# Will this change to a Trainium2 kernel pass its check?

The kernel runs 3 model parts in a row (aimv2, helium, llama1b) on the 8 cores of one Trainium2 chip. It is written with Tile and Bass and kept as a source tree under src/, which a build step joins into one file. The check builds it, runs it in the instruction-level simulator with the race detector on, and compares the outputs with a reference. The source before the change passes.

## The change

~~~diff
--- a/src/aimv2/loads.py
+++ b/src/aimv2/loads.py
@@ -25,6 +25,8 @@
     W.load("consts", table[:, rest], part=A["consts"][:, rest], key="consts")
 def fourth(nc, A, W, ins):
     down = ins["aimv2_w_down"]
-    W.load("a_wd", down[0:256, :].rearrange("(m p) n -> p m n", p=128), part=A["a_wd"][:, 0:2, :], key=("a_wd", 0))
-    W.load("a_wd", down[256:352, :], part=A["a_wd"][0:96, 2, :], key=("a_wd", 1))
+    for c in range(2):
+        cols = slice(512 * c, 512 * c + 512)
+        W.load("a_wd", down[0:256, cols].rearrange("(m p) n -> p m n", p=128), part=A["a_wd"][:, 0:2, cols], key=("a_wd", c))
+    W.load("a_wd", down[256:352, :], part=A["a_wd"][0:96, 2, :], key=("a_wd", 2))
 
--- a/src/aimv2/output.py
+++ b/src/aimv2/output.py
@@ -19,8 +19,6 @@
     out = A.f32(bank)[:, 0:256]
     for k in range(4):
         last = pe.group(nc, out[:, k * 64:(k + 1) * 64], ((A["a_wo"][:, h, 4 * g + k::8], A["a_mixS"][:, h, :]) for h in range(8)))
-        if g == k == 0:
-            A.ready["a_mixS", 0] = (L.pe, L.pe.up(last))
     n = L.pe.up(last)
     L.pe.hold(nc.vector, n)
     L.act.hold(nc.vector, at)
--- a/src/aimv2/stages.py
+++ b/src/aimv2/stages.py
@@ -23,15 +23,22 @@
 def output(K):
     with K.section("helium_twice") as (nc, A, L, W, R):
         angles.twice(nc, A, L, W)
+    with K.section("quiet_loads") as (nc, A, L, W, R):
+        W.depth = 2
+        h_loads.raw(nc, A, W, K.ins, "q")
+        loads.fourth(nc, A, W, K.ins)
+        for name in ("k", "v"):
+            h_loads.raw(nc, A, W, K.ins, name)
+        h_loads.output(nc, A, W, K.ins)
+        l_loads.cache(nc, A, W, K.ins, "K")
+        l_loads.weights(nc, A, W, K.ins)
+        l_loads.side(nc, A, W, K.ins, "v")
+        l_loads.cache(nc, A, W, K.ins, "V")
     K.warm(16)
     with K.section("aimv2_output") as (nc, A, L, W, R):
         n = projection.residual(nc, A, L, W, R)
         for g in range(2):
             s = projection.project(nc, A, L, R, g, n)
-            if g == 0:
-                L.pe.hold(nc.sync, A.ready["a_mixS", 0][1])
-                for name in ("q", "k"):
-                    h_loads.raw(nc, A, W, K.ins, name)
         pe.warm(nc, A, L, 2)
         n = projection.factor(nc, A, L, R, A["a_sq"], A["a_rs"][:, :], s, 1024, config.EPS)
         for h in range(2):
@@ -60,11 +67,6 @@
     with K.section("aimv2_up0") as (nc, A, L, W, R):
         for h, m in ((0, 0), (0, 1), (0, 2), (1, 0)):
             hidden.up(nc, A, L, R, h, m)
-            if (h, m) == (0, 0):
-                L.pe.hold(nc.sync, L.pe.n)
-                loads.fourth(nc, A, W, K.ins)
-                h_loads.raw(nc, A, W, K.ins, "v")
-                h_loads.output(nc, A, W, K.ins)
         L.ends(A, pe="a_wg a_wu a_hmT0 a_hmT1", act="a_sil0 a_sil1", dve="a_sil1 a_hid1")
 def second_up(K):
     with K.section("aimv2_up1") as (nc, A, L, W, R):
@@ -74,14 +76,15 @@
         nc.scalar.preload_act_table_set(norms.TABLES)
         for p in range(2):
             s = closing.reduce(nc, A, L, R, 0, p)
-            if p == 0:
-                L.pe.hold(nc.sync, L.pe.n)
-                l_loads.cache(nc, A, W, K.ins, "K")
         pe.warm(nc, A, L, 5)
         closing.norm(nc, A, L, R, 0, s)
         L.ends(A, pe="a_wg a_wu a_hmT1 a_rp00 a_rp01 a_sq0 ones consts", act="a_sil1 a_y0 a_sq0 a_rs0 eps",
                dve="a_y0 a_rs0 a_x1")
     K.X.move(K.A["a_uT0"][:, :, :, :], K.A["a_u0"][:, :, :], repeat="R p k t -> S p R k t")
+def last_loads(K):
+    with K.section("last_loads") as (nc, A, L, W, R):
+        l_loads.side(nc, A, W, K.ins, "k")
+        l_loads.output(nc, A, W, K.ins)
 def close(K):
     with K.section("aimv2_close") as (nc, A, L, W, R):
         for p in range(2):
--- a/src/common/stream.py
+++ b/src/common/stream.py
@@ -1,18 +1,22 @@
 class Stream:
     def __init__(self, nc, A, lanes):
         self.nc, self.A, self.lanes = nc, A, lanes
-        self.at, self.ticket, self.past = 0, {}, set()
+        self.at, self.ticket, self.past, self.sent, self.depth = 0, {}, set(), [], len(lanes.loads)
     def open(self):
         self.past |= set(self.ticket)
-        self.ticket = {}
+        self.ticket, self.sent = {}, []
     def load(self, name, src, part=None, key=None, queue=None):
         engine = queue or self.nc.sync
         lane = self.lanes.loads[self.at % len(self.lanes.loads)]
         self.at += 1
         if lane.n:
             lane.hold(engine, lane.n)
+        if len(self.sent) >= self.depth:
+            before, n = self.sent[-self.depth]
+            before.hold(engine, n)
         dst = self.A[name][:] if part is None else part
         lane.up(engine.dma_start(out=dst, in_=src), 16)
+        self.sent.append((lane, lane.n))
         self.ticket[key or name] = (lane, lane.n)
         lane.last(self.A[name])
     def hold(self, engine, *keys):
--- a/src/helium/fold.py
+++ b/src/helium/fold.py
@@ -1,5 +1,5 @@
 from concourse import mybir
-from src.helium import config
+from src.helium import config, loads
 ALU = mybir.AluOpType
 PAIRS = {"q": ("h_wq", "h_fq"), "k": ("h_wk", "h_fk"), "v": ("h_wv", "h_fv")}
 def gains(nc, A, L, W):
@@ -10,7 +10,7 @@
 def chunks(nc, A, L, W, name, ks):
     raw, out = PAIRS[name]
     w, g, first = A[raw], A["h_g"][:, 0 if name == "q" else 1, :, :], {}
-    W.hold(nc.vector, raw)
+    W.hold(nc.vector, *loads.keys(name))
     for k in ks:
         first[k] = L.dve.up(nc.vector.tensor_scalar(out=A[out][:, k, :], in0=w[:, 0, k, :], scalar1=g[:, 0, k:k + 1], scalar2=None,
                                                     op0=ALU.mult))
--- a/src/helium/loads.py
+++ b/src/helium/loads.py
@@ -3,10 +3,16 @@
     for c, name in enumerate(("helium_cos", "helium_sin")):
         W.load("h_cs", ins[name][:, :].rearrange("(i p) e -> p i e", p=128), part=A["h_cs"][:, c, :, :], key=("h_cs", c))
 def raw(nc, A, W, ins, name):
-    W.load("h_w" + name, ins["helium_w_" + name][:, :].rearrange("(c p k) m -> p c (k m)", c=2, k=8),
-           part=A["h_w" + name][:, :, :, :].rearrange("p c k m -> p c (k m)"))
+    parts = 2 if name == "q" else 1
+    for c in range(2):
+        for h in range(parts):
+            ks = slice(8 // parts * h, 8 // parts * (h + 1))
+            W.load("h_w" + name, ins["helium_w_" + name][c * 1024:(c + 1) * 1024, :].rearrange("(p k) m -> p k m", k=8)[:, ks, :],
+                   part=A["h_w" + name][:, c, ks, :], key=("h_w" + name, c, h))
+def keys(name):
+    return [("h_w" + name, c, h) for c in range(2) for h in range(2 if name == "q" else 1)]
 def output(nc, A, W, ins):
     w = ins["helium_w_o"][:, :].rearrange("(j p) n -> p j n", p=128)
-    for c in range(2):
-        W.load("h_wo", w[:, 8 * c:8 * c + 8, :], part=A["h_wo"][:, 8 * c:8 * c + 8, :], key=("h_wo", c))
+    for c in range(4):
+        W.load("h_wo", w[:, 4 * c:4 * c + 4, :], part=A["h_wo"][:, 4 * c:4 * c + 4, :], key=("h_wo", c))
 
--- a/src/helium/stages.py
+++ b/src/helium/stages.py
@@ -1,7 +1,6 @@
 from src.helium import attend as attention
 from src.helium import output as projection
 from src.helium import qkv, rope
-from src.llama1b import loads as l_loads
 def project(K, p):
     with K.section(f"helium_qkv{p}") as (nc, A, L, W, R):
         for first in (0, 2):
@@ -23,12 +22,6 @@
 def mix(K, i):
     with K.section(f"helium_mix{i}") as (nc, A, L, W, R):
         attention.mix(nc, A, L, R, i, attention.turn(nc, A, L, R, i, 0), i == 0)
-        if i == 0:
-            L.dve.hold(nc.sync, L.dve.n)
-            for which in ("k", "v"):
-                l_loads.side(nc, A, W, K.ins, which)
-            l_loads.weights(nc, A, W, K.ins)
-            l_loads.cache(nc, A, W, K.ins, "V")
         L.ends(A, pe=f"h_p{i} h_v h_pT{i} consts", act=f"h_pT{i}", dve=f"h_pT{i}")
     if i == 0:
         K.X.move(K.A["h_scoutA"][:, :, :, :], K.A["h_scout"][:, :, :], repeat="R p h t -> S p R h t")
--- a/src/llama1b/cache.py
+++ b/src/llama1b/cache.py
@@ -9,16 +9,16 @@
         L.pool.up(nc.gpsimd.tensor_copy(out=A["l_cos"][:, c, :], in_=A["l_cs"][:, 0, :]))
         L.pool.up(nc.gpsimd.tensor_scalar_mul(A["l_sin"][:, c, :], A["l_cs"][:, 1, :], 1.0 if c else -1.0))
     L.pool.last(A["l_cs"], A["l_cos"], A["l_sin"])
-def merge(nc, A, L, which):
+def merge(nc, A, L, W, which):
+    W.hold(nc.vector, "l_w" + which)
     at = 256 if which == "k" else 320
-    evac.copy(nc, L, "act", A["l_w"][:, :, at:at + 64], A["l_w" + which][:, :, :])
-    L.act.last(A["l_w"], A["l_w" + which])
-def pairs(nc, A, L, W, which, c, on):
-    lane = L.dve if on == "dve" else L.act
-    W.hold(nc.vector if on == "dve" else nc.scalar, "l_" + which)
-    for two in range(2):
-        evac.copy(nc, L, on, A[f"l_{which}2"][:, 4 * c:4 * c + 4, :, two, :], A["l_" + which][:, 8 * c + two:8 * c + 8:2, :, :])
-    lane.last(A["l_" + which], A[f"l_{which}2"])
+    L.dve.up(nc.vector.tensor_copy(out=A["l_w"][:, :, at:at + 64], in_=A["l_w" + which][:, :, :]))
+    L.dve.last(A["l_w"], A["l_w" + which])
+def pairs(nc, A, L, W, which, c):
+    W.hold(nc.vector, ("l_" + which, 2 * c), ("l_" + which, 2 * c + 1))
+    src = A["l_" + which][:, 8 * c:8 * c + 8, :, :].rearrange("p (a two) j e -> p a two j e", two=2)
+    L.dve.up(nc.vector.tensor_copy(out=A[f"l_{which}2"][:, 4 * c:4 * c + 4, :, :, :].rearrange("p a j two e -> p a two j e"), in_=src))
+    L.dve.last(A["l_" + which], A[f"l_{which}2"])
 def turn(nc, A, L, R, a, on, at):
     L.dve.hold(nc.tensor, at)
     bank = R.take(nc.tensor)
--- a/src/llama1b/loads.py
+++ b/src/llama1b/loads.py
@@ -3,13 +3,21 @@
     for c, name in enumerate(("llama1b_cos", "llama1b_sin")):
         W.load("l_cs", ins[name][0:1, :].to_broadcast((16, 32)), part=A["l_cs"][:, c, :], key=("l_cs", c))
 def cache(nc, A, W, ins, which):
-    W.load("l_" + which, ins[f"llama1b_{which.lower()}_past"][:, 0, :, :].rearrange("b (p j) e -> p b j e", j=4))
+    src = ins[f"llama1b_{which.lower()}_past"][:, 0, :, :].rearrange("b (p j) e -> p b j e", j=4)
+    for c in range(4):
+        part = slice(4 * c, 4 * c + 4)
+        W.load("l_" + which, src[:, part, :, :], part=A["l_" + which][:, part, :, :], key=("l_" + which, c))
 def weights(nc, A, W, ins):
     for n in range(2):
-        W.load("l_w", ins["llama1b_w_q"][:, :].rearrange("(r q n) m -> q n r m", r=8, n=2)[:, n, :, :], part=A["l_w"][:, n::2, 0:256], key=("l_w", n))
+        for c in range(2):
+            W.load("l_w", ins["llama1b_w_q"][:, :].rearrange("(r q n) m -> q n r m", r=8, n=2)[:, n, 4 * c:4 * c + 4, :],
+                   part=A["l_w"][:, 8 * c + n:8 * c + 8:2, 0:256], key=("l_w", n, c))
 def side(nc, A, W, ins, which):
     W.load("l_w" + which, ins["llama1b_w_" + which][:, :].rearrange("(r q n) m -> q r (n m)", r=8, n=2),
            part=A["l_w" + which][:, :, :].rearrange("q (r n) m -> q r (n m)", n=2))
 def output(nc, A, W, ins):
-    W.load("l_wo", ins["llama1b_w_o"][:, :].rearrange("(a p) n -> p a n", p=128))
+    w = ins["llama1b_w_o"][:, :].rearrange("(a p) n -> p a n", p=128)
+    for c in range(4):
+        cols = slice(512 * c, 512 * c + 512)
+        W.load("l_wo", w[:, :, cols], part=A["l_wo"][:, :, cols], key=("l_wo", c))
 
--- a/src/llama1b/stages.py
+++ b/src/llama1b/stages.py
@@ -7,28 +7,22 @@
 def constants(K):
     with K.section("llama1b_constants") as (nc, A, L, W, R):
         cache.constants(nc, A, L)
-def pairs(K):
+def pairs(K, which):
     with K.section("llama1b_pairs") as (nc, A, L, W, R):
         for c in range(2):
-            cache.pairs(nc, A, L, W, "K", c, "act")
+            cache.pairs(nc, A, L, W, which, c)
 def keys(K, which):
     with K.section("llama1b_keys") as (nc, A, L, W, R):
         for a in which:
             cache.turn(nc, A, L, R, a, "act", 0)
-def values(K):
-    with K.section("llama1b_values") as (nc, A, L, W, R):
-        for c in range(2):
-            cache.pairs(nc, A, L, W, "V", c, "dve")
 def merge(K):
     with K.section("llama1b_merge") as (nc, A, L, W, R):
         cache.angles(nc, A, L, W)
         for which in ("k", "v"):
-            cache.merge(nc, A, L, which)
+            cache.merge(nc, A, L, W, which)
 def gain(K):
     with K.section("llama1b_gain") as (nc, A, L, W, R):
         projections.gain(nc, A, L)
-        L.dve.hold(nc.sync, 1)
-        loads.output(nc, A, W, K.ins)
 def project(K):
     with K.section("llama1b_project") as (nc, A, L, W, R):
         rope.turn(nc, A, L, R, *projections.run(nc, A, L, R))
--- a/src/schedule.py
+++ b/src/schedule.py
@@ -15,10 +15,12 @@
         aimv2.down(K, 0, 0)
         aimv2.down(K, 0, 1)
         aimv2.second_up(K)
+        aimv2.last_loads(K)
         aimv2.down(K, 1, 0)
         aimv2.down(K, 1, 1)
         helium.project(K, 0)
         helium.turn(K, 0)
+        llama.pairs(K, "K")
         aimv2.rows(K, 0)
         aimv2.close(K)
         helium.scores(K, 0)
@@ -26,7 +28,6 @@
         helium.mix(K, 0)
         aimv2.rows(K, 1)
         llama.merge(K)
-        llama.pairs(K)
         K.warm(14)
         helium.scout(K)
         helium.send(K, 0)
@@ -51,7 +52,7 @@
         llama.divide(K)
         helium.mix(K, 2)
         K.warm(3)
-        llama.values(K)
+        llama.pairs(K, "V")
         llama.mix(K)
         store(K, outs[0][:, :].rearrange("(i p) n -> p i n", p=128), K.A["a_y0A"][:, :, :])
         store_block(K, outs, 0)
~~~

## Review

The diff moves many W.load calls into the section quiet_loads, ahead of aimv2_output, and drops several engine holds. The first question is where the tiles those loads fill are placed in memory, and which other files name them (a_wd, the h_w tiles, the l_ tiles); a_mixS, named in a dropped hold, is looked up too.

~~~text
$ grep -rnE '\b(a_wd|h_wq|h_wk|h_wv|h_wo|l_K|l_V|l_w|l_wk|l_wv|l_wo|l_K2|l_V2|a_mixS)\b|loads\b.*=|\.ready\b' src
src/aimv2/stages.py:22:    K.X.move(K.A["a_mixS"][:, :, :], K.A["a_mixT"][:, :], rearrange="R e (S t) -> S e R t", sizes=dict(R=8, S=8, t=64))
src/aimv2/stages.py:32:                L.pe.hold(nc.sync, A.ready["a_mixS", 0][1])
src/aimv2/stages.py:40:        L.ends(A, pe="a_wo a_mixS a_sq ones consts", act="a_xrT a_x1 a_sq a_rs eps", dve="a_xrT a_x1 a_xg a_g a_rs")
src/aimv2/stages.py:57:        L.ends(A, pe=f"a_wd a_hid{h}")
src/aimv2/config.py:9:    ("a_wo", (128, 8, 1024), BF), ("a_wg", (128, 8, 352), BF), ("a_wu", (128, 8, 352), BF), ("a_wd", (128, 3, 1024), BF),
src/aimv2/config.py:13:    ("a_mixT", (128, 512), BF), ("a_mixS", (128, 8, 64), BF),
src/aimv2/output.py:21:        last = pe.group(nc, out[:, k * 64:(k + 1) * 64], ((A["a_wo"][:, h, 4 * g + k::8], A["a_mixS"][:, h, :]) for h in range(8)))
src/aimv2/output.py:23:            A.ready["a_mixS", 0] = (L.pe, L.pe.up(last))
src/aimv2/mlp.py:30:                            ((A["a_wd"][0:w, m, k::8], A[f"a_hid{h}"][0:w, m, :]) for m, (_, w) in enumerate(config.F_CHUNKS)))
src/aimv2/loads.py:28:    W.load("a_wd", down[0:256, :].rearrange("(m p) n -> p m n", p=128), part=A["a_wd"][:, 0:2, :], key=("a_wd", 0))
src/aimv2/loads.py:29:    W.load("a_wd", down[256:352, :], part=A["a_wd"][0:96, 2, :], key=("a_wd", 1))
src/aimv2/attend.py:4:        lane, n = A.ready[part]
src/aimv2/attend.py:29:    L.act.hold(nc.tensor, A.ready["a_v", 1][1])
src/aimv2/qkv.py:25:    A.ready[TO[name], h] = (lane, n)
src/common/kit.py:4:RECEIVED = ("a_mixS", "a_hmT0", "a_hmT1", "a_rp00", "a_rp01", "a_rp10", "a_rp11", "a_uT0", "a_uT1", "a_y0A", "h_x20", "h_x21", "h_scoutA", "h_x3A",
src/common/kit.py:29:            self.A.ready.clear()
src/common/arena.py:11:        self.nc, self.end, self.t, self.ready = nc, BASE, {}, {}
src/common/lanes.py:19:        self.loads = [Lane(self, f"load{i}") for i in range(loads)]
src/common/layout.py:3:     ("a_sil0", "a_sil1", "a_hid0", "a_hid1", "l_K2", "l_V", "l_w")),
src/common/layout.py:6:    (("a_wo",), ("l_KT", "l_wo")),
src/common/layout.py:7:    (("h_wq", "h_wk", "h_wv"),
src/common/layout.py:8:     ("h_qb", "h_t2", "h_qr", "h_p0", "h_p1", "h_p2", "l_wk", "l_pT", "l_dg", "l_vx", "l_M", "l_kn", "l_a", "l_b")),
src/common/layout.py:9:    (("l_K",), ("h_pT1", "h_pT2", "l_p")),
src/common/layout.py:10:    (("a_wg", "a_wu", "a_wd"), ("l_V2", "l_yp", "l_qk", "l_v"), ("l_y2",)),
src/llama1b/mix.py:20:        pairs = [(A["l_V2"][:, a, j, :, :].rearrange("p two e -> p (two e)"), A["l_pT"][:, j, cols]) for j in range(4)]
src/llama1b/mix.py:29:    L.pe.last(A["l_p"], A["l_V2"], A["l_pT"], A["l_vx"], A["l_dg"], A["consts"])
src/llama1b/config.py:6:    ("l_w", (128, 16, 384), BF), ("l_wk", (128, 16, 64), BF), ("l_wv", (128, 16, 64), BF), ("l_wo", (128, 2, 2048), BF),
src/llama1b/config.py:8:    ("l_K", (128, 16, 4, 64), BF), ("l_V", (128, 16, 4, 64), BF), ("l_K2", (128, 8, 4, 2, 64), BF), ("l_V2", (128, 8, 4, 2, 64), BF),
src/llama1b/output.py:7:        c = L.pe.up(pe.group(nc, out, ((A["l_M"][:, g, :], A["l_wo"][:, g, cols]) for g in range(2))))
src/llama1b/output.py:11:    L.pe.last(A["l_M"], A["l_wo"])
src/llama1b/project.py:22:    q = L.pe.up(pe.group(nc, A.f32(bank)[0:16, 0:384], ((A["l_h"][:, j, :], A["l_w"][:, j, :]) for j in range(16))))
src/llama1b/project.py:23:    L.ends(A, pe="l_h l_w l_s16 l_ones", act="l_rs eps")
src/llama1b/cache.py:14:    evac.copy(nc, L, "act", A["l_w"][:, :, at:at + 64], A["l_w" + which][:, :, :])
src/llama1b/cache.py:15:    L.act.last(A["l_w"], A["l_w" + which])
src/llama1b/cache.py:27:                        [A["l_K2"][:, a, j, :, :].rearrange("p two e -> p (two e)") for j in range(4)], consts.get(A, "ident")))
src/llama1b/cache.py:33:    L.pe.last(A["l_K2"], A["consts"])
src/llama1b/loads.py:9:        W.load("l_w", ins["llama1b_w_q"][:, :].rearrange("(r q n) m -> q n r m", r=8, n=2)[:, n, :, :], part=A["l_w"][:, n::2, 0:256], key=("l_w", n))
src/llama1b/loads.py:11:    W.load("l_w" + which, ins["llama1b_w_" + which][:, :].rearrange("(r q n) m -> q r (n m)", r=8, n=2),
src/llama1b/loads.py:12:           part=A["l_w" + which][:, :, :].rearrange("q (r n) m -> q r (n m)", n=2))
src/llama1b/loads.py:14:    W.load("l_wo", ins["llama1b_w_o"][:, :].rearrange("(a p) n -> p a n", p=128))
(47 lines in all)
~~~

The grep showed that src/common/layout.py places most of these tiles in shared groups: l_V and l_w after the a_sil and a_hid tiles, l_wk opposite h_wq, h_wk and h_wv. What do the full groups say of l_K2, l_V2, l_wv, h_wo and l_wo?

~~~text
$ cat -n src/common/layout.py | sed -n '1,60p'
1	REGIONS = (
2	    (("a_x", "a_hs", "a_hT", "a_wq", "a_wk", "a_wv", "a_qT", "a_kT", "a_v", "a_mixT"),
3	     ("a_sil0", "a_sil1", "a_hid0", "a_hid1", "l_K2", "l_V", "l_w")),
4	    (("a_p",), ("a_yp00", "a_yp01"), ("a_rows0",)),
5	    (("a_pT",), ("a_yp10", "a_yp11"), ("a_rows1",)),
6	    (("a_wo",), ("l_KT", "l_wo")),
7	    (("h_wq", "h_wk", "h_wv"),
8	     ("h_qb", "h_t2", "h_qr", "h_p0", "h_p1", "h_p2", "l_wk", "l_pT", "l_dg", "l_vx", "l_M", "l_kn", "l_a", "l_b")),
9	    (("l_K",), ("h_pT1", "h_pT2", "l_p")),
10	    (("a_wg", "a_wu", "a_wd"), ("l_V2", "l_yp", "l_qk", "l_v"), ("l_y2",)),
11	)
~~~

Layout lines 2-10 put l_K2, l_V and l_w opposite the a_x to a_mixT group, l_wk opposite h_wq, h_wk and h_wv, l_wo in the group after a_wo, and l_V2 after a_wd; l_wv and h_wo are not listed. How do the kit and its sections, named in the first grep, take tiles?

~~~text
$ cat -n src/common/kit.py | sed -n '1,75p'
1	from contextlib import contextmanager
2	from concourse.mybir import EngineType as E
3	from src.common import arena, consts, exchange, lanes, pe, ring, stream
4	RECEIVED = ("a_mixS", "a_hmT0", "a_hmT1", "a_rp00", "a_rp01", "a_rp10", "a_rp11", "a_uT0", "a_uT1", "a_y0A", "h_x20", "h_x21", "h_scoutA", "h_x3A",
5	            "h_mixA0", "h_mixA1", "h_mixA2", "h_y1A0", "h_y1A1", "h_y1A2", "l_rp")
6	class Kit:
7	    def __init__(self, tc, ins, tables):
8	        self.tc, self.nc, self.ins = tc, tc.nc, ins
9	        self.A = arena.Arena(self.nc)
10	        self.A.plan(*tables)
11	        self.table = self.nc.inline_tensor(consts.table(), "consts")
12	        self.L = lanes.Lanes(tc, 12)
13	        self.W, self.R = stream.Stream(self.nc, self.A, self.L), ring.Ring(self.A, range(7))
14	        self.X, self.pid = None, None
15	    @contextmanager
16	    def exchanges(self):
17	        ordered = {E.PE, E.Activation, E.DVE, E.Pool}
18	        self.nc.gpsimd.memset(self.A["l_rp"][:, :], 0.0)
19	        with self.tc.manual_schedule(engines=ordered), exchange.opened(self.tc, [self.A[n][:] for n in RECEIVED], 24) as self.X:
20	            yield
21	    def warm(self, count):
22	        with self.section("warm") as (nc, A, L, W, R):
23	            pe.warm(nc, A, L, count)
24	    @contextmanager
25	    def section(self, name):
26	        with self.L.section(name):
27	            self.W.open()
28	            self.R.open()
29	            self.A.ready.clear()
30	            yield self.nc, self.A, self.L, self.W, self.R
~~~

The file src/common/arena.py, also named in the first grep, holds BASE and the tile table. How does it place a group?

~~~text
$ cat -n src/common/arena.py | sed -n '1,70p'
1	from src.common import layout
2	from src.common.dtypes import BF, F32
3	BASE = 16512
4	def width(shape, dtype):
5	    n = 2 if dtype == BF else 4
6	    for s in shape[1:]:
7	        n *= s
8	    return (n + 31) // 32 * 32
9	class Arena:
10	    def __init__(self, nc):
11	        self.nc, self.end, self.t, self.ready = nc, BASE, {}, {}
12	        self.banks = [nc.alloc_psum_tensor(f"bank{i}", (128, 512), F32) for i in range(8)]
13	    def place(self, name, shape, dtype=BF):
14	        t = self.nc.alloc_sbuf_tensor_at(name, tuple(shape), dtype, offset=self.end)
15	        self.end += width(shape, dtype)
16	        self.t[name] = t
17	        return t
18	    def plan(self, *tables):
19	        todo = {name: (shape, dtype) for table in tables for name, shape, dtype in table}
20	        for generations in layout.REGIONS:
21	            start = top = self.end
22	            for names in generations:
23	                self.end = start
24	                for name in names:
25	                    self.place(name, *todo.pop(name))
26	                top = max(top, self.end)
27	            self.end = top
28	        for name, (shape, dtype) in todo.items():
29	            self.place(name, shape, dtype)
30	    def __getitem__(self, name):
31	        return self.t[name]
32	    def f32(self, b):
33	        return self.banks[b][:, :]
34	    def bf16(self, b):
35	        return self.banks[b][:, :].bitcast(BF)
~~~

Arena lines 18-29 place each generation of a region at the same start offset with no release of its own, and kit line 17 lists PE, Activation, DVE and Pool, which line 19 passes to manual_schedule as its engines. What do the lanes and their section, used at kit lines 12 and 26, do with Lane.up, hold, last and ends?

~~~text
$ cat -n src/common/lanes.py | sed -n '1,60p'
1	from contextlib import contextmanager
2	class Lane:
3	    def __init__(self, home, name):
4	        self.home, self.sem, self.n, self.seen = home, home.tc.alloc_semaphore(name), 0, {}
5	    def up(self, ins, by=1):
6	        ins.then_inc(self.sem, by)
7	        self.n += by
8	        return self.n
9	    def hold(self, engine, n):
10	        if n > self.seen.get(engine.engine, 0):
11	            engine.wait_ge(self.sem, n)
12	            self.seen[engine.engine] = n
13	    def last(self, *tensors):
14	        self.home.done.setdefault((self.sem, self.n), []).extend(t[:] for t in tensors)
15	class Lanes:
16	    def __init__(self, tc, loads):
17	        self.tc, self.done = tc, None
18	        self.pe, self.act, self.dve, self.pool = (Lane(self, n) for n in ("pe", "act", "dve", "pool"))
19	        self.loads = [Lane(self, f"load{i}") for i in range(loads)]
20	    def ends(self, A, **names):
21	        for lane, text in names.items():
22	            getattr(self, lane).last(*(A[name] for name in text.split()))
23	    @contextmanager
24	    def section(self, name):
25	        lanes = [self.pe, self.act, self.dve, self.pool, *self.loads]
26	        for lane in lanes:
27	            lane.n, lane.seen = 0, {}
28	        self.done = {}
29	        with self.tc.tile_critical(name=name, done=self.done):
30	            yield
31	            for lane in lanes:
32	                if lane.n:
33	                    self.done.setdefault((lane.sem, lane.n), [])
34	        self.done = None
~~~

Lanes lines 25-34 set every count to 0 at a section, wrap it in tile_critical and give it done, a table of (semaphore, count) with tensors; lines 9-12 drop repeated waits. Layout lines 2-3 put the early l_V and l_w in the region of a_mixT, so: what do the sections around the hunks of src/aimv2/stages.py read, and when?

~~~text
$ cat -n src/aimv2/stages.py | sed -n '1,80p'
1	from src.aimv2 import close as closing
2	from src.aimv2 import config, front, loads
3	from src.aimv2 import mlp as hidden
4	from src.aimv2 import output as projection
5	from src.common import norms, pe
6	from src.helium import angles, fold
7	from src.helium import loads as h_loads
8	from src.llama1b import loads as l_loads
9	def attention(K):
10	    with K.section("aimv2_attention") as (nc, A, L, W, R):
11	        nc.scalar.preload_act_table_set(norms.TABLES)
12	        loads.first(nc, A, W, K.ins, K.table)
13	        norms.constants(nc, A, L)
14	        loads.output(nc, A, W, K.ins, 0)
15	        K.pid = nc.sync.partition_id()
16	        loads.second(nc, A, W, K.ins, K.pid)
17	        loads.output(nc, A, W, K.ins, 1)
18	        loads.third(nc, A, W, K.ins, K.table)
19	        h_loads.small(nc, A, W, K.ins)
20	        l_loads.small(nc, A, W, K.ins)
21	        front.run(nc, A, L, W, R)
22	    K.X.move(K.A["a_mixS"][:, :, :], K.A["a_mixT"][:, :], rearrange="R e (S t) -> S e R t", sizes=dict(R=8, S=8, t=64))
23	def output(K):
24	    with K.section("helium_twice") as (nc, A, L, W, R):
25	        angles.twice(nc, A, L, W)
26	    K.warm(16)
27	    with K.section("aimv2_output") as (nc, A, L, W, R):
28	        n = projection.residual(nc, A, L, W, R)
29	        for g in range(2):
30	            s = projection.project(nc, A, L, R, g, n)
31	            if g == 0:
32	                L.pe.hold(nc.sync, A.ready["a_mixS", 0][1])
33	                for name in ("q", "k"):
34	                    h_loads.raw(nc, A, W, K.ins, name)
35	        pe.warm(nc, A, L, 2)
36	        n = projection.factor(nc, A, L, R, A["a_sq"], A["a_rs"][:, :], s, 1024, config.EPS)
37	        for h in range(2):
38	            projection.spread(nc, A, L, h, n)
39	        nc.scalar.preload_act_table_set("silu_and_others")
40	        L.ends(A, pe="a_wo a_mixS a_sq ones consts", act="a_xrT a_x1 a_sq a_rs eps", dve="a_xrT a_x1 a_xg a_g a_rs")
41	    for h in range(2):
42	        K.X.move(K.A[f"a_hmT{h}"][:, :, :, :], K.A[f"a_hm{h}"][:, :, :], repeat="R p k t -> S p R k t")
43	    with K.section("helium_fold_q") as (nc, A, L, W, R):
44	        fold.gains(nc, A, L, W)
45	        fold.chunks(nc, A, L, W, "q", range(8))
46	        L.ends(A, dve="h_g2 h_g")
47	        angles.turn(nc, A, L, R)
48	        pe.warm(nc, A, L, 28)
49	def send(K, h, p):
50	    K.X.move(K.A[f"a_rp{h}{p}"][:, :, :, :], K.A[f"a_yp{h}{p}"][:, :, :, :].rearrange("p s k t -> p (s k t)"),
51	             rearrange="R p (S k t) -> S p R k t", sizes=dict(R=8, S=8, k=4, t=32))
52	def down(K, h, p):
53	    with K.section(f"aimv2_down{h}{p}") as (nc, A, L, W, R):
54	        hidden.down(nc, A, L, R, h, p, 0)
55	        if h == 0:
56	            fold.chunks(nc, A, L, W, "k", range(4 * p, 4 * p + 4))
57	        L.ends(A, pe=f"a_wd a_hid{h}")
58	    send(K, h, p)
59	def first_up(K):
60	    with K.section("aimv2_up0") as (nc, A, L, W, R):
61	        for h, m in ((0, 0), (0, 1), (0, 2), (1, 0)):
62	            hidden.up(nc, A, L, R, h, m)
63	            if (h, m) == (0, 0):
64	                L.pe.hold(nc.sync, L.pe.n)
65	                loads.fourth(nc, A, W, K.ins)
66	                h_loads.raw(nc, A, W, K.ins, "v")
67	                h_loads.output(nc, A, W, K.ins)
68	        L.ends(A, pe="a_wg a_wu a_hmT0 a_hmT1", act="a_sil0 a_sil1", dve="a_sil1 a_hid1")
69	def second_up(K):
70	    with K.section("aimv2_up1") as (nc, A, L, W, R):
71	        for m in (1, 2):
72	            hidden.up(nc, A, L, R, 1, m)
73	            fold.chunks(nc, A, L, W, "v", range(4 * m - 4, 4 * m))
74	        nc.scalar.preload_act_table_set(norms.TABLES)
75	        for p in range(2):
76	            s = closing.reduce(nc, A, L, R, 0, p)
77	            if p == 0:
78	                L.pe.hold(nc.sync, L.pe.n)
79	                l_loads.cache(nc, A, W, K.ins, "K")
80	        pe.warm(nc, A, L, 5)
~~~

Stages line 22 moves a_mixT out at the end of attention; the fold calls at lines 45, 56 and 73 stand in fold_q, down0 and up1, and last_loads comes after all three. l_V and l_w now load soon after the line 22 move: how does the move from src/common/exchange.py, imported at kit line 3, register its reads, engine and completion?

~~~text
$ grep -rnE . src/common/exchange.py
1:from contextlib import contextmanager
2:from concourse.mybir import EngineType as E
3:from concourse.replica_groups import get_cc_xor_peer_info
4:GROUPS = [list(range(8))]
5:NODE = 128
6:class Exchange:
7:    def __init__(self, tc, handle):
8:        self.tc, self.handle, self.used = tc, handle, 0
9:    def slot(self):
10:        self.used += 1
11:        return self.handle.sems[self.used - 1]
12:    def move(self, out, src, **pattern):
13:        sem = self.slot()
14:        inc = self.handle.remote_dma_broadcast_einops(out, src, remote_sem=sem, **pattern)
15:        self.handle.wait_inc(sem, inc, acquire=[out])
16:    def to_first(self, out, pairs):
17:        sem, total = self.slot(), sum(bin(peer(r, r).peer_dma_mask).count("1") * len(pairs(r)) for r in range(8))
18:        for arm in self.tc.SwitchCoreId([E.Pool], n=NODE):
19:            rank = arm.logical % 8
20:            to = peer(arm.logical, rank)
21:            for dst, src in pairs(rank):
22:                self.handle.remote_dma(dst, src, remote_sem=sem, pid=to.peer_pid, routing_id=to.peer_routing_id,
23:                                       dma_engine_mask=to.peer_dma_mask)
24:            if rank == 0:
25:                self.handle.wait_inc(sem, total, acquire=[out])
26:def peer(core, distance):
27:    return get_cc_xor_peer_info(core, distance)
28:@contextmanager
29:def opened(tc, outs, count):
30:    with tc.collective(replica_groups=GROUPS, shared_outs=outs, sems=count) as handle:
31:        yield Exchange(tc, handle)
~~~

Exchange lines 12-15 show a move issuing a remote broadcast with a remote semaphore and a wait_inc with acquire=[out]; whether the source a_mixT is held until the send has read it, those lines do not show. What do the library and docs say of the source of a remote send and of tile_critical with done?

~~~text
$ grep -rnE 'def tile_critical|def remote_dma|def wait_inc|done\b.*(sem|critical)|critical.*(clear|reset|release|done|barrier|dma)|manual_schedule.*(order|engine)' docs
(library or docs, not printed)
~~~

The grep pointed to docs/trainium-docs/programming-models/02-tile.md lines 118-160 on critical sections, without and with done; the send source was not yet explained. The question from Lanes line 29 is which tensors a consumer waits for.

~~~text
$ cat -n docs/trainium-docs/programming-models/02-tile.md | sed -n '116,182p'
(library or docs, not printed)
~~~

Lines 153-157 of the page say that with done an instruction of the body waits for work that precedes it on the tensors it accesses; that tensors put on common bytes by alloc_sbuf_tensor_at, with different names, are ordered as one tensor at a body's edges and outside bodies, unless the kernel built the SBTensorHandle itself; and that a listed semaphore's count at entry is added to the body's own wait_ge. Keys such as l_K, (h_wo, c) and (l_w, n) change in the diff: who holds on loads by key, in all of src, and what does Stream.hold do with a past or absent key?

~~~text
$ grep -rnE 'W\.hold|self\.past|self\.ticket|queue=|hold\(nc\.sync|l_loads|llama\.(values|pairs|merge)|def hold|in keys' src
src/aimv2/stages.py:8:from src.llama1b import loads as l_loads
src/aimv2/stages.py:20:        l_loads.small(nc, A, W, K.ins)
src/aimv2/stages.py:32:                L.pe.hold(nc.sync, A.ready["a_mixS", 0][1])
src/aimv2/stages.py:64:                L.pe.hold(nc.sync, L.pe.n)
src/aimv2/stages.py:78:                L.pe.hold(nc.sync, L.pe.n)
src/aimv2/stages.py:79:                l_loads.cache(nc, A, W, K.ins, "K")
src/aimv2/norm.py:6:    W.hold(nc.vector, ("a_g2", 0), ("a_g2", 1))
src/aimv2/norm.py:11:    W.hold(nc.scalar, ("a_x", i))
src/aimv2/norm.py:18:    W.hold(nc.tensor, "ident")
src/aimv2/output.py:7:    W.hold(nc.tensor, *(("a_xr", i) for i in range(4)))
src/aimv2/loads.py:7:    W.load("consts", table[:, ident], part=A["consts"][:, ident], key="ident", queue=nc.scalar)
src/aimv2/loads.py:11:        W.load("a_g2", ins[g][:].rearrange("(p k) -> p k", k=8), part=A["a_g2"][:, c, :], key=("a_g2", c), queue=nc.scalar)
src/aimv2/qkv.py:11:        W.hold(nc.tensor, "a_w" + name)
src/schedule.py:28:        llama.merge(K)
src/schedule.py:29:        llama.pairs(K)
src/schedule.py:54:        llama.values(K)
src/common/stream.py:4:        self.at, self.ticket, self.past = 0, {}, set()
src/common/stream.py:6:        self.past |= set(self.ticket)
src/common/stream.py:7:        self.ticket = {}
src/common/stream.py:8:    def load(self, name, src, part=None, key=None, queue=None):
src/common/stream.py:16:        self.ticket[key or name] = (lane, lane.n)
src/common/stream.py:18:    def hold(self, engine, *keys):
src/common/stream.py:19:        for key in keys:
src/common/stream.py:20:            assert key in self.ticket or key in self.past, key
src/common/stream.py:21:            if key in self.ticket:
src/common/stream.py:22:                lane, n = self.ticket[key]
src/common/lanes.py:9:    def hold(self, engine, n):
src/llama1b/stages.py:30:        L.dve.hold(nc.sync, 1)
src/llama1b/cache.py:7:    W.hold(nc.gpsimd, ("l_cs", 0), ("l_cs", 1))
src/llama1b/cache.py:18:    W.hold(nc.vector if on == "dve" else nc.scalar, "l_" + which)
src/helium/stages.py:4:from src.llama1b import loads as l_loads
src/helium/stages.py:27:            L.dve.hold(nc.sync, L.dve.n)
src/helium/stages.py:29:                l_loads.side(nc, A, W, K.ins, which)
src/helium/stages.py:30:            l_loads.weights(nc, A, W, K.ins)
src/helium/stages.py:31:            l_loads.cache(nc, A, W, K.ins, "V")
src/helium/angles.py:3:    W.hold(nc.gpsimd, ("h_cs", 0), ("h_cs", 1))
src/helium/fold.py:6:    W.hold(nc.vector, "h_g2")
src/helium/fold.py:13:    W.hold(nc.vector, raw)
~~~

Stream lines 19-22 assert that a key is known and wait only if it belongs to the present section; of the printed W.hold lines, fold.py:13 and cache.py:18 concern loads whose keys the diff splits, and the diff rewrites both. Two points remain for the docs: does Tile keep a send's source such as a_mixT until the send has read it, and may a vector copy have four free dimensions?

~~~text
$ grep -rnE 'local_sem|(send|remote DMA).*(source|src)|(source|src).*(of a send|of the send|remote)|(four|4|five|5|3|three)[ -](free )?(dim|D access|D pattern)|[45]D (AP|access)|free dim.*(at most|up to|max)|(at most|up to|max).*free dim' docs
(library or docs, not printed)
~~~

Line 319 of 02-tile.md touches, among other things, on sends that are given local_sem=, an argument that exchange line 14 does not pass; neither source retention nor a four-dimension limit on tensor_copy was shown. Stages lines 9-22 list no tile ends in attention, and lines 69-84 none for h_wv: where in src are the a_x to a_mixT group and raw listed as finished?

~~~text
$ grep -rnE '(last|ends)\(.*(raw|\bw\b|out|a_(x|hs|hT|w|qT|kT|v|mixT|p|pT)\b)|ends\(A, .*a_(x|hs|hT|wq|qT|kT|v|mixT)\b|^ +(pe|act|dve|pool)=f?"|a_mixT|A\[raw\]' src
src/aimv2/stages.py:22:    K.X.move(K.A["a_mixS"][:, :, :], K.A["a_mixT"][:, :], rearrange="R e (S t) -> S e R t", sizes=dict(R=8, S=8, t=64))
src/aimv2/stages.py:83:               dve="a_y0 a_rs0 a_x1")
src/aimv2/config.py:13:    ("a_mixT", (128, 512), BF), ("a_mixS", (128, 8, 64), BF),
src/aimv2/front.py:50:    L.dve.last(A["a_mixT"])
src/aimv2/front.py:51:    L.ends(A, pe="a_hs a_hT a_wq a_wk a_wv a_qT a_kT a_v a_p a_pT consts", act="a_x a_junk a_ss eps a_qT a_kT a_v a_p a_pT a_stat",
src/aimv2/front.py:52:           dve="a_x a_g a_ss a_hs a_hT a_kT a_p a_pT a_stat")
src/aimv2/attend.py:35:    out = A["a_mixT"][:, :].rearrange("p (s i t) -> p i s t", s=8, i=4)[:, 2 * h:2 * h + 2, :, :]
src/common/layout.py:2:    (("a_x", "a_hs", "a_hT", "a_wq", "a_wk", "a_wv", "a_qT", "a_kT", "a_v", "a_mixT"),
src/helium/output.py:15:    L.pe.last(A["h_wo"], A["h_scoutA"], A["h_x20"], A["consts"])
src/helium/fold.py:12:    w, g, first = A[raw], A["h_g"][:, 0 if name == "q" else 1, :, :], {}
src/helium/fold.py:21:    L.dve.last(A[raw], A[out], A["h_g"])
src/helium/attend.py:55:        L.dve.last(A["h_scout"])
~~~

The last grep showed the ends: src/aimv2/front.py lines 50-52 list a_mixT on dve and a_x to a_v among pe, act and dve; src/helium/fold.py line 21 lists raw on dve. This verdict asks whether those lists and Tile's alias tracking suffice for early l_V, l_w and l_wk loads; the send's source retention and the copy's dimension limit remain unread.

## Verdict

1. The change gathers most weight loads in quiet_loads and last_loads, cuts most of them into more parts (not l_wk and l_wv) and drops the PE and DVE holds on sync.
2. l_V, l_w against a_x to a_mixT (layout 2-3): the loads formerly came in helium_mix0. Now they come in quiet_loads, and their order behind the earlier tenants rests on Tile's treatment of aliases at a section's edges (02-tile.md 153-154), with ends from front.py 50-52. The a_mixT send (stages 22) stays open: no line read shows how its source is kept. Exchange 14 passes no local_sem, so Tile likely tracks it.
3. l_wk against h_wq, h_wk, h_wv (layout 7-8): last_loads follows the folds of stages 45, 56 and 73, and fold.py 21 lists raw. Closed, if line 21 covers the last read.
4. Load counts: lane.hold precedes reuse, and a depth wait looks back two loads, or twelve by default, and takes the lane and count stored for that one load. Counts of listed semaphores continue across sections (02-tile.md 157). Closed.
5. Keys: Stream 20-22 accepts past keys, and the holds use the new names. Closed.
6. Deadlock: kit 17-19 orders four engines as written; the sync waits point backward. No cycle is seen.
7. Values: the split slices cover the same rows and columns, and pairs keeps its index map. Whether tensor_copy accepts four free dimensions is open, but likely.
8. The alias in step 2 weighs most; Tile's tracking likely holds it. The kernel passes.

Forecast: passes.

## The check

~~~text
tile_stack_aimv2_helium_llama1b.py: 43 modules, 1392 lines
Relative error of output 0 in the simulator: 3.955e-03
Relative error of output 1 in the simulator: 6.541e-03
Relative error of output 2 in the simulator: 7.869e-03
1 passed
~~~

## What the pass rests on

The check passed on the changed kernel; it does not show why. Layout lines 7-8 put l_wk in the generation after h_wq, h_wk and h_wv, and last_loads follows the fold of h_wv in second_up. What shapes in the configs decide which of the three tiles l_wk shares bytes with?

~~~text
$ grep -rnE '"(h_w[qkv]|h_qb|h_t2|h_qr|h_p[012]|l_wk|l_K|h_pT1|h_pT2)"|^[A-Z_, ]+ = .*[0-9]' src
src/aimv2/config.py:2:EPS = 1e-5
src/aimv2/config.py:3:NEXT_EPS = 1e-6
src/aimv2/config.py:4:SCALE = 0.088388348
src/aimv2/config.py:5:F_CHUNKS = ((0, 128), (128, 128), (256, 96))
src/common/kit.py:4:RECEIVED = ("a_mixS", "a_hmT0", "a_hmT1", "a_rp00", "a_rp01", "a_rp10", "a_rp11", "a_uT0", "a_uT1", "a_y0A", "h_x20", "h_x21", "h_scoutA", "h_x3A",
src/common/arena.py:3:BASE = 16512
src/common/dtypes.py:2:BF = mybir.dt.bfloat16
src/common/consts.py:4:WIDTH = {"ident": 128, "mask": 128, "swap": 128, "own": 256, "lane": 16, "odd": 16, "rep": 64}
src/common/consts.py:11:TENSORS = [("consts", (128, TOTAL), BF), ("ones", (128, 128), BF), ("eps", (128, 2), F32)]
src/common/layout.py:7:    (("h_wq", "h_wk", "h_wv"),
src/common/layout.py:8:     ("h_qb", "h_t2", "h_qr", "h_p0", "h_p1", "h_p2", "l_wk", "l_pT", "l_dg", "l_vx", "l_M", "l_kn", "l_a", "l_b")),
src/common/layout.py:9:    (("l_K",), ("h_pT1", "h_pT2", "l_p")),
src/common/exchange.py:4:GROUPS = [list(range(8))]
src/common/exchange.py:5:NODE = 128
src/common/pe.py:1:SPARE = 7
src/common/norms.py:5:EPS = {1e-5: 0, 1e-6: 1}
src/llama1b/config.py:2:EPS = 1e-6
src/llama1b/config.py:3:SCALE = 0.125
src/llama1b/config.py:4:PITCH = 72
src/llama1b/config.py:6:    ("l_w", (128, 16, 384), BF), ("l_wk", (128, 16, 64), BF), ("l_wv", (128, 16, 64), BF), ("l_wo", (128, 2, 2048), BF),
src/llama1b/config.py:8:    ("l_K", (128, 16, 4, 64), BF), ("l_V", (128, 16, 4, 64), BF), ("l_K2", (128, 8, 4, 2, 64), BF), ("l_V2", (128, 8, 4, 2, 64), BF),
src/helium/stages.py:8:        L.ends(A, pe=f"a_uT{p} h_fq h_fk h_fv", act="h_qb", dve="h_qb")
src/helium/config.py:2:SCALE = 0.088388348
src/helium/config.py:3:SCOUT = 16
src/helium/config.py:5:    ("h_wq", (128, 2, 8, 256), BF), ("h_wk", (128, 2, 8, 128), BF), ("h_wv", (128, 2, 8, 128), BF), ("h_wo", (128, 16, 256), BF),
src/helium/config.py:9:    ("h_qb", (128, 4, 384), BF), ("h_t2", (128, 3, 384), BF), ("h_qr", (128, 3, 384), BF),
src/helium/rope.py:7:    qb, t2, qr = (A[n][:, 0:3, tok] for n in ("h_qb", "h_t2", "h_qr"))
src/helium/fold.py:4:PAIRS = {"q": ("h_wq", "h_fq"), "k": ("h_wk", "h_fk"), "v": ("h_wv", "h_fv")}
src/helium/attend.py:12:        nc.tensor.matmul(s[:, 0:n], A["h_qr"][:, 1 + h, tok], A["h_qr"][:, 0, 0:n], start=True, stop=False)
src/helium/qkv.py:2:HEADS = (("h_fk", 0), ("h_fq", 0), ("h_fq", 128), ("h_fv", 0))
src/helium/qkv.py:13:        dst = A["h_qb"][:, first + c, 128 * part:128 * part + w]
src/helium/qkv.py:23:                   [A["h_qb"][:, 3, i * 128:(i + 1) * 128] for i in blocks], consts.get(A, "ident"))
~~~

Per partition h_wq takes 8192 bytes (2 x 8 x 256 x 2), h_wk and h_wv 4096 each, so h_wv begins at 12288; h_qb, h_t2 and h_qr take 3072, 2304 and 2304. The sizes of h_p0, h_p1 and h_p2, not shown, fix the offset of l_wk: what are they in src/helium/config.py?

~~~text
$ cat -n src/helium/config.py | sed -n '1,24p'
1	from src.common.dtypes import BF, F32
2	SCALE = 0.088388348
3	SCOUT = 16
4	TENSORS = [
5	    ("h_wq", (128, 2, 8, 256), BF), ("h_wk", (128, 2, 8, 128), BF), ("h_wv", (128, 2, 8, 128), BF), ("h_wo", (128, 16, 256), BF),
6	    ("h_g2", (128, 2, 8), BF), ("h_g", (128, 2, 2, 8), F32),
7	    ("h_fq", (128, 8, 256), BF), ("h_fk", (128, 8, 128), BF), ("h_fv", (128, 8, 128), BF),
8	    ("h_cs", (128, 2, 3, 64), BF), ("h_cs2", (128, 2, 3, 64, 2), BF), ("h_csT", (128, 2, 384), BF),
9	    ("h_qb", (128, 4, 384), BF), ("h_t2", (128, 3, 384), BF), ("h_qr", (128, 3, 384), BF),
10	    ("h_v", (128, 3, 128), BF), ("h_x20", (128, 1, 256), BF), ("h_x21", (128, 2, 256), BF),
11	    ("h_scout", (128, 2, 16), BF), ("h_scoutA", (128, 8, 2, 16), BF), ("h_x3", (128, 2, 16), BF), ("h_x3A", (128, 8, 2, 16), BF),
12	]
13	for _i in range(3):
14	    _n = 128 * (_i + 1)
15	    TENSORS += [(f"h_stat{_i}", (128, 3, 2), F32), (f"h_p{_i}", (128, 2, _n), BF), (f"h_pT{_i}", (128, _i + 1, 2, 128), BF),
16	                (f"h_mix{_i}", (128, 2, 128), BF), (f"h_mixA{_i}", (128, 8, 2, 128), BF),
17	                (f"h_y1{_i}", (128, 256), BF), (f"h_y1A{_i}", (128, 8, 256), BF)]
~~~

The three h_p tiles take 512, 1024 and 1536 bytes, so l_wk starts at 3072 + 2304 + 2304 + 3072 = 10752, ends at 12800, and covers the first 512 bytes of h_wv, which begins at 12288. Which lines of src/schedule.py put last_loads behind the folds?

~~~text
$ cat -n src/schedule.py | sed -n '1,32p'
1	from src.aimv2 import config as a_config
2	from src.aimv2 import stages as aimv2
3	from src.common import consts, kit
4	from src.helium import config as h_config
5	from src.helium import stages as helium
6	from src.llama1b import config as l_config
7	from src.llama1b import stages as llama
8	def run(tc, ins, outs):
9	    K = kit.Kit(tc, ins, (consts.TENSORS, a_config.TENSORS, h_config.TENSORS, l_config.TENSORS))
10	    with K.exchanges():
11	        aimv2.attention(K)
12	        llama.constants(K)
13	        aimv2.output(K)
14	        aimv2.first_up(K)
15	        aimv2.down(K, 0, 0)
16	        aimv2.down(K, 0, 1)
17	        aimv2.second_up(K)
18	        aimv2.last_loads(K)
19	        aimv2.down(K, 1, 0)
20	        aimv2.down(K, 1, 1)
21	        helium.project(K, 0)
22	        helium.turn(K, 0)
23	        llama.pairs(K, "K")
24	        aimv2.rows(K, 0)
25	        aimv2.close(K)
26	        helium.scores(K, 0)
27	        helium.divide(K, 0)
28	        helium.mix(K, 0)
29	        aimv2.rows(K, 1)
30	        llama.merge(K)
31	        K.warm(14)
32	        helium.scout(K)
~~~

Schedule lines 17-18 put last_loads right behind second_up, whose fold of h_wv (stages line 73 before the change) reads chunks 0 to 3 first. If the two lines trade places, l_wk lands on bytes 12288 to 12800 before that fold. Does the run then refuse the fold's read of h_wv?

The order of last_loads behind second_up in src/schedule.py guards the raw weights h_wv. The tile l_wk occupies bytes 10752 to 12800 of the region, and h_wv begins at 12288, so the c = 0 parts of its chunks 0 and 1 (256 bytes each) lie under l_wk. With the two lines swapped, Tile should order the fold behind the l_wk load as an alias, so no race is expected; the fold of chunks 0 to 3 in aimv2_up1 should read h_wv bytes that were last written through l_wk, a bad read.

~~~diff
--- a/src/schedule.py
+++ b/src/schedule.py
@@ -14,8 +14,8 @@
         aimv2.first_up(K)
         aimv2.down(K, 0, 0)
         aimv2.down(K, 0, 1)
+        aimv2.last_loads(K)
         aimv2.second_up(K)
-        aimv2.last_loads(K)
         aimv2.down(K, 1, 0)
         aimv2.down(K, 1, 1)
         helium.project(K, 0)
~~~

The build likely succeeds and the simulator likely stops with a bad read: the DVE fold of h_wv in aimv2_up1 should read bytes potentially conflicting with l_wk, without a race report.

~~~text
tile_stack_aimv2_helium_llama1b.py: 43 modules, 1392 lines
E   concourse.bass_interp.WorkerFailure: Worker process crashed during simulation: 1 (exit code 1), 2 (exit code 1), 3 (exit code 1), 4 (exit code 1), 5 (exit code 1), 6 (exit code 1), 7 (exit code 1), 8 (exit code 1)
E   Worker 1 raised RuntimeError: Attempt to read data for sbuf tensor timed_kernel/h_wv_124 (id: 36) accessed memory that's potentially conflicting with
E     - timed_kernel/l_wk_131 (debug: Some(OpDebugInfo(OpDebugInfoData { op_name: None, tensorizer_id: None, filename: Some("tile_stack_aimv2_helium_llama1b.py"), lineno: Some(683), bass_funcname: Some("common_arena__Arena.place"), kernel_name: Some("test_tile_stack_aimv2_helium_llama1b:timed_kernel"), 
E    [len(self.mem_ids) = 141]
E   caused by RuntimeError: in instruction I-1171: OpDebugInfo(OpDebugInfoData { op_name: None, tensorizer_id: None, filename: Some("tile_stack_aimv2_helium_llama1b.py"), lineno: Some(519), bass_funcname: Some("helium_fold__chunks"), kernel_name: Some("test_tile_stack_aimv2_helium_llama1b:timed_kernel"), 
E   (The other workers' errors are in this exception's `raised`, and on stderr.)
1 failed
~~~

## Why

In src/common/layout.py, l_wk shares a region with h_wq, h_wk and h_wv. By the printed shapes it covers bytes 10752 to 12800 of that region, and h_wv begins at 12288. In the changed src/schedule.py, last_loads, which loads l_wk, stands behind second_up, whose fold.chunks calls read h_wv; that version passed. With the two lines swapped, worker 1 stopped in helium_fold__chunks: its read of h_wv met memory potentially conflicting with l_wk, and the printed output names no race. The runs do not isolate what keeps the early l_V and l_w loads apart from the earlier tiles of their region, nor what the depth waits in src/common/stream.py do. In these runs, the kernel held with the load of l_wk written after the last fold of h_wv, and failed with it written ahead of the folds of h_wv.

Read before the verdict: src/common/layout.py:1-60, src/common/kit.py:1-75, src/common/arena.py:1-70, src/common/lanes.py:1-60, src/aimv2/stages.py:1-80, docs/trainium-docs/programming-models/02-tile.md:116-182.
